# Will this change to a Trainium2 kernel pass its check?

The kernel runs 3 model parts in a row (pythia, gemma, granited) on the 8 cores of one Trainium2 chip. It is written with Tile and Bass and kept as a source tree under src/, which a build step joins into one file. The check builds it, runs it in the instruction-level simulator with the race detector on, and compares the outputs with a reference. The source before the change passes.

## The change

~~~diff
--- a/src/common/plan.py
+++ b/src/common/plan.py
@@ -67,7 +67,7 @@
     },
     "gemma": {
         "xT": (0, 1, 6), "k": (2,), "v": (3,), "rot": (7,), "q": (4, 5), "scores": (6,), "probs": (1,), "mix": (7,),
-        "gain": (2,), "warm": (4, 5, 5, 5), "row": (1,), "y": (2, 3), "mean_y": (0,), "mean_x": (6,), "x1T": (0, 7),
+        "gain": (2,), "warm": (3, 4, 5, 5, 5), "row": (1,), "y": (2, 3), "mean_y": (0,), "mean_x": (6,), "x1T": (0, 7),
         "r2": (6,), "unit": (4, 5, 2, 3), "unit_relay": (2, 3, 4, 5, 0, 1), "down": (6, 7), "mean_z": (0,),
     },
     "granited": {"s": (6,), "kt": (5, 0), "mm": (1, 2, 3), "small": (4,)},
--- a/src/gemma/down.py
+++ b/src/gemma/down.py
@@ -10,7 +10,12 @@
 ORDER = [(r, g, j) for some in (range(6), (6, 7)) for g in range(NG) for r in some for j in range(3)]
 def product(k, t):
     z = k.bank("down", [P, COLS])
-    accumulate(k.nc, z[:], [(k.hid[t, g][:, r, j, :], k.w_down[9 * r + 3 * g + j]) for r, g, j in ORDER])
+    pairs = [(k.hid[t, g][:, r, j, :], k.w_down[9 * r + 3 * g + j]) for r, g, j in ORDER]
+    first = len(ORDER) // 3 if t > 1 else len(ORDER)
+    accumulate(k.nc, z[:], pairs[:first], last=first == len(ORDER))
+    if t > 1:
+        finish(k, t - 2)
+        accumulate(k.nc, z[:], pairs[first:], first=False)
     my_share(k, t, "z", z[:])
     k.last_part = times(k.nc, k.zg[t % 2][:], z[:], k.g_m2[:])
 def finish(k, t):
@@ -32,11 +37,10 @@
     for t in range(NT):
         product(k, t)
         share(k, t, "z")
-        if t:
-            finish(k, t - 1)
-        else:
+        if t == 0:
             k.ex_hid.settle()
         yield
+    finish(k, NT - 2)
 def finish_last(k):
     finish(k, NT - 1)
 
--- a/src/gemma/heads.py
+++ b/src/gemma/heads.py
@@ -1,7 +1,7 @@
 from src.common.base import ACTF, P
 from src.common.exchange import open_block
 from src.common.handover import own_columns
-from src.common.matmul import accumulate, transposed
+from src.common.matmul import accumulate, keep_warm, transposed
 from src.common.order import run
 from src.common.softmax import exp_rows, masked_shift, scale_rows
 from src.gemma.config import CAP, COLS, NT, SCORE
@@ -17,6 +17,8 @@
     for g, engine in enumerate(("dve", "act", "dve")):
         transpose_x(k, 0, (g,), engine)
     input_stats(k, 0)
+def warm_up(k):
+    keep_warm(k, k.consts.ident, 20, P)
 def first_pair(k):
     for g, engine in enumerate(("dve", "act", "dve")):
         transpose_x(k, 1, (g,), engine)
--- a/src/schedule.py
+++ b/src/schedule.py
@@ -4,7 +4,7 @@
 from src.gemma import plan as gemma_plan
 from src.gemma.down import down, finish_last, next_rows, store_tile
 from src.gemma.gate_up import later_groups
-from src.gemma.heads import attention, first_pair, first_tile, k_and_v, open_kv, second_pair
+from src.gemma.heads import attention, first_pair, first_tile, k_and_v, open_kv, second_pair, warm_up
 from src.gemma.middle import first_group, output_projections
 from src.granited import loads as granited_loads
 from src.granited import plan as granited_plan
@@ -39,6 +39,7 @@
     k.loads.advance()
     open_kv(k)
     first_tile(k)
+    warm_up(k)
     run(parts)
     first_pair(k)
     k.loads.advance()
@@ -62,13 +63,13 @@
     run(tiles, 1)
     run(steps, 1)
     k.loads.advance(g.last_part)
-    store_tile(g, 0)
     run(tiles, 1)
     run(steps)
     k.loads.advance(g.last_part)
-    store_tile(g, 1)
+    store_tile(g, 0)
     run(tiles)
     k.loads.advance(g.last_part)
+    store_tile(g, 1)
     take_input(k, next_rows(g))
     k.behind_send[0, "mix"] = [lambda: finish_last(g)]
     k.behind_send[0, "x"], k.behind_send[1, "mix"] = [lambda: store_tile(g, 2)], [lambda: store_tile(g, 3)]
~~~

## Review

The diff changes product and down in src/gemma/down.py so that finish(k, t - 2) runs inside product between two parts of one accumulation. What do product, finish, finish_last and store_tile read and write, and which buffers are indexed by t % 2?

~~~text
$ cat -n src/gemma/down.py | sed -n '1,75p'
1	from src.common.base import F32, P
2	from src.common.exchange import open_block, row_halves
3	from src.common.handover import store
4	from src.common.matmul import accumulate
5	from src.common.vector import add_scaled, times
6	from src.gemma.config import COLS, D, NG, NT
7	from src.gemma.consts import row_gain
8	from src.gemma.oproj import my_share, scale, share
9	from src.gemma.plan import allocate_down
10	ORDER = [(r, g, j) for some in (range(6), (6, 7)) for g in range(NG) for r in some for j in range(3)]
11	def product(k, t):
12	    z = k.bank("down", [P, COLS])
13	    accumulate(k.nc, z[:], [(k.hid[t, g][:, r, j, :], k.w_down[9 * r + 3 * g + j]) for r, g, j in ORDER])
14	    my_share(k, t, "z", z[:])
15	    k.last_part = times(k.nc, k.zg[t % 2][:], z[:], k.g_m2[:])
16	def finish(k, t):
17	    add_scaled(k.nc, k.out_mine[t][:], k.zg[t % 2][:], scale(k, t, "z"), k.x1[:, t, :])
18	    rows = k.out_rows[t]
19	    if t:
20	        k.ex_out.root(rows, k.out_mine[t][:], lambda rank: rows[:, rank, :])
21	    else:
22	        k.ex_out.all_gather(row_halves(lambda rank, part: rows[part, rank, :], k.out_mine[t]), rows, 32)
23	def store_tile(k, t):
24	    store(k, k.nc.sync, slice(P * t, P * t + P), slice(0, D), k.out_rows[t][:].rearrange("p r c -> p (r c)"))
25	def next_rows(k):
26	    return k.out_rows[0][0:32].rearrange("p r c -> p (r c)")[:, 0:2048]
27	def down(k):
28	    allocate_down(k)
29	    k.map.free("xs")
30	    k.g_m2 = row_gain(k, k.map.tile("xs", "g_m2", [P, COLS], F32), 1)
31	    k.ex_out = open_block(k, "gemma_out", [k.rows["z"], *k.out_rows], 2 * NT, 6)
32	    for t in range(NT):
33	        product(k, t)
34	        share(k, t, "z")
35	        if t:
36	            finish(k, t - 1)
37	        else:
38	            k.ex_hid.settle()
39	        yield
40	def finish_last(k):
41	    finish(k, NT - 1)
~~~

The lines show zg[t % 2] written by times at line 15 and read by add_scaled at line 17; finish also sends through k.ex_out, and store_tile reads k.out_rows[t]. In src/schedule.py, named in the diff, how many tiles of down run before each store_tile, and what stands between them?

~~~text
$ cat -n src/schedule.py | sed -n '22,90p'
22	    k.loads = pythia_loads.batches(k)
23	    k.loads.advance()
24	    head(k)
25	    second(k)
26	    k.loads.advance()
27	    up_beside_attention(k)
28	    up_rest(k)
29	    return k
30	def pythia_to_gemma(program, p, ins, out):
31	    parts = pythia_down(p)
32	    run(parts, 1)
33	    k = gemma_plan.begin(program, ins, out)
34	    k.loads = gemma_loads.batches(k)
35	    k.loads.advance()
36	    run(parts, 1)
37	    k.x = p.y
38	    gemma_plan.allocate_attention(k)
39	    k.loads.advance()
40	    open_kv(k)
41	    first_tile(k)
42	    run(parts)
43	    first_pair(k)
44	    k.loads.advance()
45	    k_and_v(k)
46	    p.sums.settle()
47	    second_pair(k)
48	    return k
49	def gemma_stages(k):
50	    last = attention(k)
51	    output_projections(k, last)
52	    first_group(k)
53	def gemma_to_granited(program, g, ins, out):
54	    k = granited_plan.begin(program, ins, out)
55	    k.loads, k.keys_relay = granited_loads.batches(k), Relay(k, "keys", ("pe", "dve", "act"))
56	    load_small(k)
57	    later_groups(g)
58	    tiles, steps = down(g), prepare(k)
59	    run(tiles, 1)
60	    k.loads.advance(g.last_part)
61	    run(steps, 1)
62	    run(tiles, 1)
63	    run(steps, 1)
64	    k.loads.advance(g.last_part)
65	    store_tile(g, 0)
66	    run(tiles, 1)
67	    run(steps)
68	    k.loads.advance(g.last_part)
69	    store_tile(g, 1)
70	    run(tiles)
71	    k.loads.advance(g.last_part)
72	    take_input(k, next_rows(g))
73	    k.behind_send[0, "mix"] = [lambda: finish_last(g)]
74	    k.behind_send[0, "x"], k.behind_send[1, "mix"] = [lambda: store_tile(g, 2)], [lambda: store_tile(g, 3)]
75	    behind_attention(k, 0, first_attention(k))
76	    g.ex_out.settle()
77	    return k
78	def schedule(program, ins, outs):
79	    p = pythia_stages(program, ins["pythia"], outs[0])
80	    g = pythia_to_gemma(program, p, ins["gemma"], outs[1])
81	    gemma_stages(g)
82	    r = gemma_to_granited(program, g, ins["granited"], outs[2])
83	    for n in range(1, LAYERS):
84	        layer(r, n)
85	    for block in (r.ex, r.ex_rows):
86	        block.settle()
~~~

The lines show down advanced one tile at a time, so after the change finish(0) runs in the third tile, before share 2, and pythia's parts surround the new warm_up. The diff adds bank 3 to gemma's warm entry in src/common/plan.py; which banks does that file give per use, to gemma and to pythia?

~~~text
$ cat -n src/common/plan.py | sed -n '1,80p'
1	SBUF_BYTES = 212480
2	ALIGN = 32
3	def stack(at, **sizes):
4	    out = {}
5	    for name, size in sizes.items():
6	        assert size % ALIGN == 0, (name, size)
7	        out[name] = (at, size)
8	        at += size
9	    assert at <= SBUF_BYTES, (out, at)
10	    return out
11	REGIONS = {
12	    "shared": stack(210688, shared=1792),
13	    "pythia": {
14	        **stack(0, wup=51200, hmT=20480, head=89600),
15	        **stack(161280, att=28960, hid=10240, mix=3072, early=4480, late=2656),
16	        **stack(0, res=10560, part0=5120),
17	        **stack(16384, y=20480),
18	        **stack(64512, part1=5120, spare=4096),
19	        **stack(94720, dn=66560, recv=20480, sum=7680),
20	    },
21	    "gemma": {
22	        **stack(36864, w_qkv=18432, xT0=9216, xT1=9216, wo=9216, wr=9216, w0=24576, qkv=18432, mixT=16384, q=8192),
23	        **stack(184320, low=5920, att=12384),
24	        **stack(0, hid3=18432, hid0=18432, hid2=18432, hid1=18432),
25	        **stack(116736, h2=18432, w1=24576, w2=24576),
26	        **stack(190240, x1T=4096, mlp=8288, tok=928, first=2176, xs=2304, x1=2656),
27	        **stack(135168, down1=8064),
28	        **stack(159744, out=18432),
29	        **stack(82944, mine=5632),
30	    },
31	    "granited": {
32	        **stack(116736, kv_raw=4096, kv=4096, s0=8192, small=2048),
33	        **stack(143360, s1=8192, s2=8192),
34	        **stack(18432, s3=8192, s4=8192),
35	        **stack(55296, s5=8192, s6=8192),
36	        **stack(36864, s7=8192, s8=8192),
37	        **stack(73728, s9=8192),
38	        **stack(92160, s10=8192, s11=8192, s12=8192),
39	        **stack(135168, s13=8192),
40	        **stack(0, act=6144, xm=2048, gain=2048, recv2=3968, xt=1024),
41	        **stack(178176, recv=6144, const=18304),
42	        **stack(184320, gain_rows=4096),
43	        **stack(82944, rows=4096),
44	    },
45	}
46	LIVE = (
47	    "pythia: wup hmT head att hid mix early late",
48	    "pythia: wup hmT dn att hid mix early late",
49	    "pythia: res part0 y part1 spare dn recv sum hid mix late, gemma: w_qkv wo wr first",
50	    "pythia: res part0 y part1 spare recv sum late, gemma: w_qkv first xT0 wo wr w0 qkv mixT q att xs",
51	    "pythia: y, gemma: w_qkv first xT0 xT1 wo wr w0 qkv mixT q low att xs",
52	    "gemma: wo wr w0 h2 mixT low x1T mlp tok first xs x1 w2",
53	    "gemma: hid3 hid0 hid2 hid1 wo wr w0 h2 w1 w2 low x1T mlp tok first xs x1, shared: shared",
54	    "gemma: hid0 hid1 hid2 hid3 wo w0 down1 out mine tok first xs x1, granited: kv_raw kv s0 small s1 s2 const recv",
55	    "gemma: hid1 hid2 hid3 wo w0 down1 out mine tok first xs x1, granited: kv_raw kv s0 small s1 s2 s3 s4 const recv",
56	    "gemma: hid2 hid3 wo w0 down1 out mine tok first xs x1, granited: kv_raw kv s0 small s1 s2 s3 s4 s5 s6 const recv",
57	    "gemma: hid3 wo w0 down1 out mine tok first xs x1,"
58	    "granited: kv_raw kv s0 small s1 s2 s3 s4 s5 s6 s7 s8 const recv",
59	    "gemma: out mine tok first xs x1, granited: kv_raw kv s0 small s1 s2 s3 s4 s5 s6 s7 s8 s9 s10 s11 s12 s13 const"
60	    " recv act xm gain recv2 xt, shared: shared",
61	)
62	BANKS = {
63	    "pythia": {
64	        "warm": (3,), "ga": (6,), "rot": (2,), "norm": (4, 5, 6, 7), "norm3": (6, 7, 6), "qkv": (0, 1, 2, 3, 4, 5),
65	        "qkt": (0, 1, 5, 6), "scores": (2,), "probs": (3,), "values": (7,), "mix": (6,), "bup": (6,),
66	        "up": (4, 5, 0, 1), "down": (0, 1, 2, 3), "sums": (4, 5),
67	    },
68	    "gemma": {
69	        "xT": (0, 1, 6), "k": (2,), "v": (3,), "rot": (7,), "q": (4, 5), "scores": (6,), "probs": (1,), "mix": (7,),
70	        "gain": (2,), "warm": (4, 5, 5, 5), "row": (1,), "y": (2, 3), "mean_y": (0,), "mean_x": (6,), "x1T": (0, 7),
71	        "r2": (6,), "unit": (4, 5, 2, 3), "unit_relay": (2, 3, 4, 5, 0, 1), "down": (6, 7), "mean_z": (0,),
72	    },
73	    "granited": {"s": (6,), "kt": (5, 0), "mm": (1, 2, 3), "small": (4,)},
74	}
75	def check():
76	    for line in LIVE:
77	        used = []
78	        for part in line.split(","):
79	            layer, names = part.strip().split(":")
80	            used += [(*REGIONS[layer][name], f"{layer} {name}") for name in names.split()]
~~~

The import in src/gemma/down.py takes my_share, scale and share from src/gemma/oproj.py. Which banks and tiles do they use, and what does scale place on the engines?

~~~text
$ cat -n src/gemma/oproj.py | sed -n '1,70p'
1	from src.common.base import P
2	from src.common.matmul import accumulating, transposed
3	from src.common.norms import gain, rstd_pow, square_sum
4	from src.common.vector import add_scaled, times
5	from src.gemma.config import COLS, EPS, ROOT_D
6	MEANS = "yxz"
7	def my_share(k, t, n, values):
8	    i = MEANS.index(n)
9	    square_sum(k.nc, values, k.junk[:, 0 : values.shape[1]], ROOT_D, k.tok[t]["mine"][:, i : i + 1])
10	def share(k, t, n):
11	    nc, i = k.nc, MEANS.index(n)
12	    ps = k.bank("row", [1, P])
13	    nc.tensor.matmul(ps[:], k.tok[t]["mine"][:, i : i + 1], k.consts.ident32[:], start=True, stop=True)
14	    row = k.row[n][32 * t : 32 * t + 1, :]
15	    k.last_row = nc.scalar.copy(row, ps[:])
16	    block = k.ex_out if n == "z" else k.ex_mix
17	    block.everyone(k.rows[n][32 * t : 32 * t + 8, :], row, "R p q -> S (R p) q")
18	def output_projection(k, t):
19	    y = k.bank("y", [P, COLS])
20	    yield from accumulating(k.nc, y[:], [(k.mixT[t][:, i // 2, i % 2, :], k.wo[:, i, :]) for i in range(16)], (7,))
21	    my_share(k, t, "y", y[:])
22	    times(k.nc, k.yg[t][:], y[:], k.g_a2[:])
23	def scale(k, t, n):
24	    nc, eight = k.nc, slice(32 * t, 32 * t + 8)
25	    ps = k.bank("mean_" + n, [P, 1])
26	    nc.tensor.matmul(ps[:], k.rows[n][eight, :], k.consts.ones32[eight, 0:1], start=True, stop=True)
27	    r = k.tok[t]["r"][:, 2 * MEANS.index(n) : 2 * MEANS.index(n) + 2]
28	    nc.vector.tensor_scalar_add(r[:, 0:1], ps[:], EPS)
29	    rstd_pow(k, r[:, 1:2], r[:, 0:1])
30	    return r[:, 1:2]
31	def residual(k, t):
32	    r = scale(k, t, "y")
33	    add_scaled(k.nc, k.x1[:, t, :], k.yg[t][:], r, k.xs[:, t, :])
34	    my_share(k, t, "x", k.x1[:, t, :])
35	def mlp_input(k, t):
36	    nc = k.nc
37	    main = k.x1[:, t, 0:256].rearrange("p (m j) -> p j m", j=2)
38	    rest = k.x1[:, t, 256:288].rearrange("p (m j) -> p j m", j=2)
39	    ps = transposed(k, "x1T", [P, 2, P], [main[:, j, :] for j in range(2)])
40	    ps_rest = transposed(k, "x1T", [16, 2, P], [rest[:, j, :] for j in range(2)])
41	    a, b = k.x1T[t]
42	    for j in range(2):
43	        gain(nc, "dve", a[:, j, :], ps[:, j, :], k.gm[:, j : j + 1])
44	    k.ex_h.everyone(k.h_main[t][:].rearrange("p (R j) q -> p R j q", j=2), a[:], "R p j q -> S p R j q")
45	    for j in range(2):
46	        k.last_x1T = nc.vector.tensor_scalar_mul(b[:, j, :], ps_rest[:, j, :], k.gr[:, j : j + 1])
47	    k.ex_h.everyone(k.h_rest[t][:], b[:], "R i j q -> S (R i) j q")
48	def mlp_scale(k, t):
49	    r = scale(k, t, "x")
50	    gain(k.nc, "dve", k.diag[:], k.consts.ident32[:], r)
51	    yield
52	    ps = k.bank("r2", [P, P])
53	    k.nc.tensor.matmul(ps[:], k.consts.ones32[:], k.diag[:], start=True, stop=True)
54	    k.nc.vector.tensor_copy(k.r2[:, t, :], ps[:])
~~~

The plan gives gemma's warm the banks (4, 5, 5, 5), and lists bank 3 for v, y, unit and unit_relay; pythia's down has (0, 1, 2, 3); scale uses one matmul in the mean bank, one add on nc.vector and a call of rstd_pow. Where do the bank method, accumulate, keep_warm and the uses of the warm name stand in src?

~~~text
$ grep -rnE 'def bank|BANKS|keep_warm|def accumulate|def accumulating|"warm"|bank\("(down|v|k|sums|row|mean_)|def (open_block|everyone|root|all_gather|settle|store|run|behind)|behind_send|out_mine|out_rows|zg\b' src
src/pythia/sums.py:27:def store_rows(k, i):
src/pythia/down.py:22:    banks = [k.bank("down", [P, CW]) for _ in range(2)]
src/pythia/head.py:2:from src.common.matmul import keep_warm
src/pythia/head.py:13:    keep_warm(k, k.mask, n, T - P)
src/pythia/attention.py:23:        k.av[i] = k.bank("values", [P, HC, HD + 1])
src/schedule.py:73:    k.behind_send[0, "mix"] = [lambda: finish_last(g)]
src/schedule.py:74:    k.behind_send[0, "x"], k.behind_send[1, "mix"] = [lambda: store_tile(g, 2)], [lambda: store_tile(g, 3)]
src/gemma/down.py:12:    z = k.bank("down", [P, COLS])
src/gemma/down.py:15:    k.last_part = times(k.nc, k.zg[t % 2][:], z[:], k.g_m2[:])
src/gemma/down.py:17:    add_scaled(k.nc, k.out_mine[t][:], k.zg[t % 2][:], scale(k, t, "z"), k.x1[:, t, :])
src/gemma/down.py:18:    rows = k.out_rows[t]
src/gemma/down.py:20:        k.ex_out.root(rows, k.out_mine[t][:], lambda rank: rows[:, rank, :])
src/gemma/down.py:22:        k.ex_out.all_gather(row_halves(lambda rank, part: rows[part, rank, :], k.out_mine[t]), rows, 32)
src/gemma/down.py:23:def store_tile(k, t):
src/gemma/down.py:24:    store(k, k.nc.sync, slice(P * t, P * t + P), slice(0, D), k.out_rows[t][:].rearrange("p r c -> p (r c)"))
src/gemma/down.py:26:    return k.out_rows[0][0:32].rearrange("p r c -> p (r c)")[:, 0:2048]
src/gemma/down.py:31:    k.ex_out = open_block(k, "gemma_out", [k.rows["z"], *k.out_rows], 2 * NT, 6)
src/gemma/consts.py:3:from src.common.matmul import keep_warm, row_to_all
src/gemma/consts.py:20:    keep_warm(k, k.zeros, n, 256)
src/gemma/plan.py:82:    k.out_rows = m.tiles("out", "out_rows", NT, [P, N_CORES, COLS])
src/gemma/plan.py:83:    k.out_mine = m.tiles("mine", "out_mine", NT, [P, COLS])
src/gemma/plan.py:84:    k.zg = m.tiles("mine", "zg", 2, [P, COLS], F32)
src/gemma/qkv.py:36:    ps = k.bank("k", [P, 256])
src/gemma/qkv.py:46:    ps = k.bank("v", [P, 2, P])
src/gemma/oproj.py:12:    ps = k.bank("row", [1, P])
src/gemma/oproj.py:25:    ps = k.bank("mean_" + n, [P, 1])
src/common/handover.py:3:def store(k, queue, rows, cols, tile):
src/common/arena.py:2:from src.common.plan import ALIGN, BANKS, REGIONS, check
src/common/arena.py:15:    def bank(self, n, shape, dtype=F32, name="ps"):
src/common/arena.py:20:        self.arena, self.regions, self.banks = arena, REGIONS[layer], BANKS.get(layer, {})
src/common/arena.py:47:    def bank(self, use, shape, dtype=F32):
src/common/relay.py:24:def bank_pipeline(relay, name, steps, banks, read, emptied_read=()):
src/common/order.py:7:def run(steps, count=None):
src/common/order.py:20:    def run(self, n=None):
src/common/plan.py:62:BANKS = {
src/common/plan.py:64:        "warm": (3,), "ga": (6,), "rot": (2,), "norm": (4, 5, 6, 7), "norm3": (6, 7, 6), "qkv": (0, 1, 2, 3, 4, 5),
src/common/plan.py:70:        "gain": (2,), "warm": (4, 5, 5, 5), "row": (1,), "y": (2, 3), "mean_y": (0,), "mean_x": (6,), "x1T": (0, 7),
src/common/matmul.py:2:def accumulate(nc, out, pairs, first=True, last=True, **how):
src/common/matmul.py:9:def accumulating(nc, out, pairs, pauses=()):
src/common/matmul.py:32:def keep_warm(k, zeros, n, cols=512):
(56 lines in all)
~~~

The grep pointed to src/common/arena.py line 47 for bank, to src/common/matmul.py lines 2 and 32 for accumulate and keep_warm, and to out_mine as four tiles and zg as two in region mine. How does bank pick a PSUM tile?

~~~text
$ cat -n src/common/arena.py | sed -n '1,65p'
1	from src.common.base import BF16, BYTES, F32
2	from src.common.plan import ALIGN, BANKS, REGIONS, check
3	BANK_BYTES = 2048
4	def tile_bytes(shape, dtype):
5	    size = BYTES[dtype]
6	    for n in shape[1:]:
7	        size *= n
8	    return (size + ALIGN - 1) // ALIGN * ALIGN
9	def by_slice(steps, tiles):
10	    return [(tile, i) for (a, b), tile in zip(steps, tiles) for i in range(b - a)]
11	class Arena:
12	    def __init__(self, sbuf, psum):
13	        check()
14	        self.sbuf, self.psum, self.made = sbuf, psum, 0
15	    def bank(self, n, shape, dtype=F32, name="ps"):
16	        self.made += 1
17	        return self.psum.tile(list(shape), dtype, name=f"{name}_{self.made}", offset=n * BANK_BYTES)
18	class Map:
19	    def __init__(self, arena, layer):
20	        self.arena, self.regions, self.banks = arena, REGIONS[layer], BANKS.get(layer, {})
21	        self.used, self.turns = dict.fromkeys(self.regions, 0), {}
22	        self.calls = dict.fromkeys(self.banks, 0)
23	    def _reserve(self, region, name, size):
24	        start, room = self.regions[region]
25	        at = self.used[region]
26	        assert at + size <= room, (region, name, at, size, room)
27	        self.used[region] = at + size
28	        return start + at
29	    def tile(self, region, name, shape, dtype=BF16):
30	        at = self._reserve(region, name, tile_bytes(shape, dtype))
31	        return self.arena.sbuf.tile(list(shape), dtype, name=name, offset=at)
32	    def tiles(self, region, name, n, shape, dtype=BF16):
33	        return [self.tile(region, f"{name}{i}", shape, dtype) for i in range(n)]
34	    def turn(self, region, name, shape, dtype=BF16, n=2):
35	        size = tile_bytes(shape, dtype)
36	        if (region, name) not in self.turns:
37	            self.turns[region, name] = [self._reserve(region, name, n * size), size, 0]
38	        at, room, count = ring = self.turns[region, name]
39	        assert size <= room, (region, name, size, room)
40	        ring[2] += 1
41	        return self.arena.sbuf.tile(list(shape), dtype, name=name, offset=at + count % n * room)
42	    def free(self, *regions):
43	        for region in regions:
44	            self.used[region] = 0
45	            for key in [k for k in self.turns if k[0] == region]:
46	                del self.turns[key]
47	    def bank(self, use, shape, dtype=F32):
48	        banks = self.banks[use]
49	        n = banks[self.calls[use] % len(banks)]
50	        self.calls[use] += 1
51	        return self.arena.bank(n, shape, dtype, use)
~~~

The earlier grep pointed to src/common/matmul.py lines 2 and 32. What start and stop flags do accumulate's first and last arguments set, and what does keep_warm write, with which operand and bank?

~~~text
$ cat -n src/common/matmul.py | sed -n '1,50p'
1	from src.common.base import BF16, P
2	def accumulate(nc, out, pairs, first=True, last=True, **how):
3	    pairs = list(pairs)
4	    for n, (stationary, moving) in enumerate(pairs):
5	        ins = nc.tensor.matmul(
6	            out, stationary, moving, start=first and n == 0, stop=last and n == len(pairs) - 1, **how
7	        )
8	    return ins
9	def accumulating(nc, out, pairs, pauses=()):
10	    pairs = list(pairs)
11	    for n, (stationary, moving) in enumerate(pairs):
12	        nc.tensor.matmul(out, stationary, moving, start=n == 0, stop=n == len(pairs) - 1)
13	        if n in pauses:
14	            yield
15	def blockwise(nc, out, stationary, moving, first, last):
16	    return nc.tensor.matmul(out, stationary, moving, start=first, stop=last, skip_group_check=True)
17	def transposes(nc, outs, sources, ident):
18	    for out, source in zip(outs, sources, strict=True):
19	        ins = nc.tensor.transpose(out, source, ident)
20	    return ins
21	def transposed(k, use, shape, sources, ident=None):
22	    ps = k.bank(use, shape, BF16)
23	    transposes(k.nc, [ps[:, i, :] for i in range(shape[1])], sources, k.consts.ident[:] if ident is None else ident)
24	    return ps
25	def rows_to_columns(k, ps, rows, square):
26	    for i in range(rows.shape[1]):
27	        k.nc.tensor.matmul(ps[:, i, :], rows[:, i, :], k.consts.ident[square, square], start=True, stop=True)
28	def row_to_all(k, ps, row):
29	    k.nc.tensor.matmul(ps, k.consts.ones_row[:], row, start=True, stop=True)
30	def copy(nc, engine, out, source):
31	    return nc.vector.tensor_copy(out, source) if engine == "dve" else nc.scalar.copy(out, source)
32	def keep_warm(k, zeros, n, cols=512):
33	    ps = k.bank("warm", [P, cols])
34	    for _ in range(n):
35	        k.nc.tensor.matmul(ps[:], zeros[:, 0:P], zeros[:, 0:cols], start=True, stop=True)
~~~

The arena lines show bank taking the next entry of its tuple at a fixed PSUM offset, so the first warm use gets bank 3; accumulate passes start and stop only at the outer ends. The grep gave src/pythia/down.py line 22 as the down banks. Does pythia hold bank 3 open when warm_up runs?

~~~text
$ cat -n src/pythia/down.py | sed -n '1,60p'
1	from src.common.base import N_CORES, P
2	from src.common.matmul import accumulate
3	from src.common.relay import Relay, bank_pipeline
4	from src.pythia.attention import owns_rest
5	from src.pythia.config import CW, NF, NT
6	from src.pythia.sums import add_and_share, last_residual, open_sums, residuals, store_rows, sum_last
7	def down_matmuls(k, ps, i, c0, w):
8	    nc = k.nc
9	    ts, cs = slice(i * P, (i + 1) * P), slice(c0, c0 + w)
10	    pairs = [(k.mixT[:, j, ts], k.w_o[j][:, cs]) for j in range(2)]
11	    pairs += [(k.hid[f][:, ts], k.w_down[f][:, cs]) for f in range(NF)]
12	    accumulate(nc, ps, pairs[:-1], last=False)
13	    for arm in nc.tensor.switch_core_id(n=128):
14	        if owns_rest(arm.logical % N_CORES, i):
15	            accumulate(nc, ps, [(k.mixR[:, ts], k.w_o[2][:, cs])], first=False, last=False)
16	    return accumulate(nc, ps, pairs[-1:], first=False)
17	def down_group(k, n, g, part):
18	    chunks = [(a, CW) for a in range(0, g.n * CW, CW)]
19	    if g is k.groups[-1]:
20	        a, w = chunks.pop()
21	        chunks += [(a, w // 2), (a + w // 2, w // 2)]
22	    banks = [k.bank("down", [P, CW]) for _ in range(2)]
23	    steps = [
24	        (
25	            lambda ps, a=a, w=w: down_matmuls(k, ps[:, 0:w], g.i, g.c0 + a, w), "act",
26	            lambda ps, a=a, w=w: k.nc.scalar.copy(part[:, a : a + w], ps[:, 0:w]), [part] * (a == chunks[-1][0]),
27	        )
28	        for a, w in chunks
29	    ]
30	    bank_pipeline(k.down_relay, f"down{n}", steps, banks, [*k.w_down, *k.w_o, k.mixT, k.mixR, *k.hid])
31	def down(k):
32	    k.down_relay = Relay(k, "down", ("pe", "act"))
33	    k.rest_block.settle()
34	    open_sums(k)
35	    residuals(k)
36	    last_residual(k)
37	    yield
38	    parts = []
39	    for n, g in enumerate(k.groups):
40	        region = f"part{min(n, NT - 1) % 2}"
41	        if n in (2, 3):
42	            k.sums.release(parts[n - 2])
43	            k.map.free(region)
44	        parts.append(k.map.tile(region, f"parts{n}", [P, g.n * CW]))
45	        down_group(k, n, g, parts[n])
46	        g.sums.send(parts[n])
47	        if n:
48	            add_and_share(k, k.groups[n - 1])
49	        if n > 1:
50	            store_rows(k, n - 2)
51	    yield
52	    sum_last(k)
53	    store_rows(k, NT - 1)
~~~

The lines show the one bank pair of each down_group taken and used before the second yield, so the groups come earlier than warm_up only if they run in that part; run(parts, 1) twice precedes it. The diff moves sends of k.ex_out made by open_block, imported from src/common/exchange.py. How does a block count arrivals and free its slots?

~~~text
$ cat -n src/common/exchange.py | sed -n '1,80p'
1	import concourse.bass as bass
2	from src.common.base import GROUP, N_CORES
3	from src.common.routes import BY_XOR, TO_ROOT, arms, engines, route
4	RING = 59
5	class Exchange:
6	    def __init__(self, tc):
7	        self.tc, self.blocks = tc, []
8	def open_block(k, name, outs, arrivals, lanes, pile=False):
9	    blocks = k.exchange.blocks
10	    blocks.append(Block(k.exchange.tc, name, outs, arrivals, lanes, pile, first=not blocks))
11	    return blocks[-1]
12	class Block:
13	    def __init__(self, tc, name, outs, arrivals, lanes, pile, first):
14	        self.tc, self.pile = tc, pile
15	        n = RING if first else arrivals + lanes
16	        self.block = tc.collective(replica_groups=GROUP, shared_outs=[o[:] for o in outs], sems=n, stream=name)
17	        self.cc = self.block.__enter__()
18	        slots = list(self.cc.sems)[n - arrivals - lanes :]
19	        self.arrivals, self.lanes = slots[:arrivals], slots[arrivals:]
20	        self.unread = []
21	        self.expected = {}
22	    def arrival(self):
23	        sem = self.arrivals.pop(0)
24	        self.expected[id(sem)] = 0
25	        return sem
26	    def landed(self, sem, acquire):
27	        return self.cc.wait_inc(sem, self.expected.pop(id(sem)), acquire=[a[:] for a in acquire])
28	    def turn(self):
29	        self.lanes.append(self.lanes.pop(0))
30	    def _lane(self):
31	        lane = self.lanes[0]
32	        if not self.pile:
33	            self.turn()
34	            while any(u[0] is lane for u in self.unread):
35	                self.settle_oldest()
36	        return lane
37	    def settle_oldest(self):
38	        lane = self.unread[0][0]
39	        mine = [u for u in self.unread if u[0] is lane]
40	        self.unread = [u for u in self.unread if u[0] is not lane]
41	        count = sum(u[1] for u in mine)
42	        sources = [source for u in mine for source in u[2]]
43	        self.cc.wait_inc(lane, count, acquire_for_writing=sources, block_collective=True)
44	    def settle(self, keep=0):
45	        while len(self.unread) > keep:
46	            self.settle_oldest()
47	    def release(self, tile):
48	        while any(source.tensor.name == tile[:].tensor.name for u in self.unread for source in u[2]):
49	            self.settle_oldest()
50	    def _sent(self, lane, count, sources):
51	        if self.block is not None:
52	            self.block.__exit__(None, None, None)
53	            self.block = None
54	        self.unread.append((lane, count, sources))
55	    def broadcast(self, dst, src, to=None, **pattern):
56	        arrived, lane = to or self.arrivals.pop(0), self._lane()
57	        inc = self.cc.remote_dma_broadcast_einops(dst, src, remote_sem=arrived, local_sem=lane, **pattern)
58	        self._sent(lane, self.tc.nc.gpsimd.remote_dma_broadcast_local_sem_inc, [src])
59	        if to is None:
60	            self.cc.wait_inc(arrived, inc, acquire=[dst])
61	        else:
62	            self.expected[id(to)] += inc
63	    def everyone(self, dst, src, pattern):
64	        self.broadcast(dst, src, repeat=pattern)
65	    def direct(self, sends, landing, packets=None):
66	        arrived, lane = self.arrivals.pop(0), self._lane()
67	        due, sent = [], set()
68	        for rank, chip in arms(self.tc):
69	            due = due or arriving(sends, chip)
70	            mine = [(route(chip[rank], chip[to], mask), chip[to], dst, src) for to, mask, dst, src in sends(rank, chip)]
71	            self.cc.remote_dma_fused([transfer(*one, arrived, packets) for one in mine], local_sem=lane)
72	            sent.add(sum(engines(mask) for mask, *_ in mine))
73	            if len(set(due)) > 1 and due[rank]:
74	                self.cc.wait_inc(arrived, due[rank], acquire=[landing[:]])
75	        (count,) = sent
76	        self._sent(lane, count, [src for *_, src in mine])
77	        if len(set(due)) == 1:
78	            self.cc.wait_inc(arrived, due[0], acquire=[landing[:]])
79	    def to_mate(self, dst, src, landing):
80	        self.direct(lambda rank, chip: [(rank ^ 1, None, dst(rank), src(rank))], landing)
~~~

The lines give each send its own arrival semaphore, and six lanes taken in turn and settled when reused; the order of the sends within ex_out stays z0, z1, out 0, z2, out 1, z3, out 2, out 3. The first warm use takes bank 3: which calls reach src/gemma/consts.py line 20, and where do pipelines stand?

~~~text
$ grep -rnE 'warm|bank_pipeline\(|from src.gemma.consts|def (prepare|open_kv|k_and_v|transpose_x|allocate_attention)|\.ident\b|^NT|NT =|NT, |"kt"|"mm"|"small"' src
src/pythia/sums.py:7:from src.pythia.config import CW, D, NT, OT
src/pythia/sums.py:13:    k.y = m.tiles("y", "y", NT, [P, D])
src/pythia/down.py:30:    bank_pipeline(k.down_relay, f"down{n}", steps, banks, [*k.w_down, *k.w_o, k.mixT, k.mixR, *k.hid])
src/pythia/config.py:3:NT = T // P
src/pythia/head.py:2:from src.common.matmul import keep_warm
src/pythia/head.py:12:def warm(k, n):
src/pythia/head.py:13:    keep_warm(k, k.mask, n, T - P)
src/pythia/head.py:31:    warm(k, 6)
src/pythia/head.py:36:    warm(k, 11)
src/pythia/head.py:55:    warm(k, 4)
src/pythia/consts.py:4:from src.pythia.config import D, FQ, HD, KD, NF, NT, ROT, T
src/pythia/consts.py:9:    k.consts.ident
src/pythia/consts.py:34:        k.stream.beside(k.nc.gpsimd, k.angles[j * NT : (j + 1) * NT, :], rows)
src/pythia/consts.py:43:    k.cos2 = k.map.tile("early", "cos2", [P, NT, 2 * ROT], F32)
src/pythia/consts.py:44:    k.sin2 = k.map.tile("early", "sin2", [P, NT, 2 * ROT], F32)
src/pythia/consts.py:53:    ps = transposed(k, "bup", [P, 1, NF], [k.bup16[:]], k.consts.ident[:NF, :NF])
src/pythia/plan.py:4:from src.pythia.config import D, FQ, FU, HC, HD, KD, NF, NT, SPLIT, T
src/pythia/plan.py:12:    k.v = m.tile("att", "v", [P, NT, HC, HD + 1])
src/pythia/up.py:60:    bank_pipeline(Relay(k, "up", ("pe", "act")), "up", steps, banks, [*k.w_up, k.hmT], [k.bup])
src/pythia/attention.py:7:from src.pythia.config import FQ, HC, HD, NT, REST, SCALE, T
src/pythia/attention.py:19:    k.pt[i, h] = k.map.turn("att", "pt", [P, NT, P])
src/gemma/down.py:7:from src.gemma.consts import row_gain
src/gemma/down.py:31:    k.ex_out = open_block(k, "gemma_out", [k.rows["z"], *k.out_rows], 2 * NT, 6)
src/gemma/config.py:3:NT = 4
src/gemma/consts.py:3:from src.common.matmul import keep_warm, row_to_all
src/gemma/consts.py:19:def warm(k, n):
src/gemma/consts.py:20:    keep_warm(k, k.zeros, n, 256)
src/gemma/plan.py:4:from src.gemma.config import COLS, D, HD, KD, NG, NT, T
src/gemma/plan.py:15:    k.xs = m.tile("xs", "xs", [P, NT, COLS])
src/gemma/plan.py:23:def allocate_attention(k):
src/gemma/plan.py:29:    k.rot_raw = m.tile("qkv", "rot_raw", [P, 2, NT, P])
src/gemma/plan.py:31:    k.rot = m.tile("qkv", "rot", [P, 2, NT, P])
src/gemma/plan.py:37:    k.qT = m.tiles("q", "qT", NT, [P, 2, P])
src/gemma/plan.py:38:    k.mix = m.tiles("q", "mix", NT, [P, 2, P])
src/gemma/plan.py:39:    k.mixT = m.tiles("mixT", "mixT", NT, [P, N_CORES, 2, P])
src/gemma/plan.py:57:    k.yg = m.tiles("w2", "yg", NT, [P, COLS], F32)
src/gemma/plan.py:58:    k.h_main = m.tiles("h2", "h_main", NT, [P, 16, P])
src/gemma/plan.py:59:    k.h_rest = m.tiles("h2", "h_rest", NT, [P, 2, P])
src/gemma/plan.py:67:    k.x1 = m.tile("x1", "x1", [P, NT, COLS])
src/gemma/plan.py:69:    k.r2 = m.tile("mlp", "r2", [P, NT, P], F32)
(96 lines in all)
~~~

The lines showed NT = 4 in src/gemma/config.py and bank_pipeline at src/pythia/down.py line 30; the list was cut before all warm calls showed, so that part stays open. How does src/common/relay.py, found at line 24 by the earlier grep, hand banks 2 and 3 back to Tile before warm_up's new tile on bank 3?

~~~text
$ cat -n src/common/relay.py | sed -n '1,60p'
1	from contextlib import contextmanager
2	class Relay:
3	    def __init__(self, k, name, engines):
4	        nc = k.nc
5	        self.tc = k.tc
6	        self.queues = {"pe": nc.tensor, "dve": nc.vector, "act": nc.scalar}
7	        self.sems = {e: k.tc.alloc_semaphore(f"{name}_{e}") for e in engines}
8	    @contextmanager
9	    def section(self, name):
10	        self.counts, self.done = dict.fromkeys(self.sems, 0), {}
11	        with self.tc.tile_critical(name=name, done=self.done):
12	            yield self
13	            for engine in self.sems:
14	                if self.counts[engine]:
15	                    self.finished((self.sems[engine], self.counts[engine]), [])
16	    def signal(self, engine, ins):
17	        ins.then_inc(self.sems[engine], 1)
18	        self.counts[engine] += 1
19	        return self.sems[engine], self.counts[engine]
20	    def wait(self, engine, mark):
21	        self.queues[engine].wait_ge(*mark)
22	    def finished(self, mark, tiles):
23	        self.done.setdefault(mark, []).extend(t[:] for t in tiles)
24	def bank_pipeline(relay, name, steps, banks, read, emptied_read=()):
25	    out = []
26	    with relay.section(name):
27	        for n, (fill, engine, empty, tiles) in enumerate(steps):
28	            ps = banks[n % len(banks)]
29	            if n >= len(banks):
30	                relay.wait("pe", out[n - len(banks)])
31	            full = relay.signal("pe", fill(ps))
32	            relay.wait(engine, full)
33	            out.append(relay.signal(engine, empty(ps)))
34	            relay.finished(out[-1], tiles)
35	        for n in range(max(0, len(steps) - len(banks)), len(steps)):
36	            relay.finished(out[n], [banks[n % len(banks)]])
37	        relay.finished(full, read)
38	        relay.finished(out[-1], emptied_read)
~~~

Relay lines 35 and 36 mark each bank finished only at its emptying copy's count, so a new tile on bank 3 has a mark to wait for. Open remain the gemma callers of warm and a PE accumulation left open across another matmul: where in src/gemma do warm, the paused output_projection and scale's callers stand?

~~~text
$ grep -rnE 'warm\(|accumulating\(|output_projection|residual\(|mlp_scale\(|mlp_input\(|scale\(k, t|k\.rows =|k\.rows\[|k\.row =|"tok"|"first"|k\.v\b.*bank|bank\("|def (k_and_v|first_tile|first_pair|second_pair|open_kv)' src/gemma
src/gemma/down.py:12:    z = k.bank("down", [P, COLS])
src/gemma/down.py:17:    add_scaled(k.nc, k.out_mine[t][:], k.zg[t % 2][:], scale(k, t, "z"), k.x1[:, t, :])
src/gemma/down.py:31:    k.ex_out = open_block(k, "gemma_out", [k.rows["z"], *k.out_rows], 2 * NT, 6)
src/gemma/consts.py:13:    ps = k.bank("gain", [P, COLS])
src/gemma/consts.py:19:def warm(k, n):
src/gemma/consts.py:20:    keep_warm(k, k.zeros, n, 256)
src/gemma/plan.py:8:    k.ga_raw = m.tile("first", "ga_raw", [P, KD])
src/gemma/plan.py:9:    k.g2_raw = m.tile("first", "g2_raw", [1, 2, COLS])
src/gemma/plan.py:10:    k.gm_raw = m.tile("first", "gm_raw", [P, 2])
src/gemma/plan.py:11:    k.gr_raw = m.tile("first", "gr_raw", [16, 2])
src/gemma/plan.py:12:    k.junk = m.tile("first", "junk", [P, COLS])
src/gemma/plan.py:13:    k.sx, k.sx_eps, k.ra = (m.tile("first", name, [P, NT], F32) for name in ("sx", "sx_eps", "ra"))
src/gemma/plan.py:14:    k.ga = m.tile("first", "ga", [P, KD], F32)
src/gemma/plan.py:51:    k.row = {n: m.tile("low", f"row_{n}", [P, P], F32) for n in "yx"}
src/gemma/plan.py:52:    k.rows = {n: m.tile("low", f"rows_{n}", [P, P], F32) for n in "yx"}
src/gemma/plan.py:62:            "mine": m.tile("tok", f"mine{t}", [P, 8], F32),
src/gemma/plan.py:63:            "r": m.tile("tok", f"r{t}", [P, 8], F32),
src/gemma/plan.py:85:    k.row["z"], k.rows["z"] = m.tile("mine", "row_z", [P, P], F32), m.tile("mine", "rows_z", [P, P], F32)
src/gemma/middle.py:7:from src.gemma.oproj import mlp_input, mlp_scale, output_projection, residual, share
src/gemma/middle.py:9:def output_projections(k, a3):
src/gemma/middle.py:13:    warm(k, 14)
src/gemma/middle.py:14:    o0, o1, o2, o3 = (output_projection(k, t) for t in range(NT))
src/gemma/middle.py:26:    warm(k, 10)
src/gemma/middle.py:27:    residual(k, 0)
src/gemma/middle.py:30:    mlp_input(k, 0)
src/gemma/middle.py:32:    residual(k, 1)
src/gemma/middle.py:34:    warm(k, 12)
src/gemma/middle.py:36:    mlp_input(k, 1)
src/gemma/middle.py:37:    warm(k, 8)
src/gemma/middle.py:38:    residual(k, 2)
src/gemma/middle.py:42:    s0, s1, s2, s3 = (mlp_scale(k, t) for t in range(NT))
src/gemma/middle.py:46:    mlp_input(k, 2)
src/gemma/middle.py:48:    residual(k, 3)
src/gemma/middle.py:52:    mlp_input(k, 3)
src/gemma/qkv.py:36:    ps = k.bank("k", [P, 256])
src/gemma/qkv.py:37:    yield from accumulating(k.nc, ps[:], [(k.wk[:, c, :], k.xT[u][:, c, :]) for c in range(KD)], (8,))
src/gemma/qkv.py:46:    ps = k.bank("v", [P, 2, P])
src/gemma/qkv.py:55:    ps, cols = k.bank("q", [P, 2, P]), slice(P * (t % 2), P * (t % 2) + P)
src/gemma/qkv.py:58:        yield from accumulating(k.nc, ps[:, h, :], pairs, (8, 17)[: 2 - h])
src/gemma/heads.py:12:def open_kv(k):
(60 lines in all)
~~~

The grep put gemma's warm calls at src/gemma/middle.py lines 13, 26, 34 and 37, so those keep banks 4, 5, 5, 5 behind warm_up's bank 3, and showed other accumulations that pause in src/gemma/qkv.py. The prepare steps and the group check were not read. Does the changed kernel pass the check?

## Verdict

1. The change runs finish(t - 2) inside product(t), splits the down accumulation in two, delays two stores and adds warm_up.
2. zg: before, finish(t - 1) followed product(t). Now finish(0) and finish(1) read zg[0] and zg[1] before times in products 2 and 3 overwrites them (down.py lines 15 and 17); finish(2) and finish(3) read the new values. Closed.
3. Sends: ex_out keeps z0, z1, out 0, z2, out 1, z3, out 2, out 3. Each send takes its own arrival semaphore, and the six lanes turn in the same order (exchange.py). Closed within the block; the order against sends of the prepare steps was not read and stays open.
4. Memory: finish(3) already used mine, x1 and tok after all the steps, and plan.py's last LIVE line keeps these and out live. Each store still follows its finish. Closed.
5. Banks: down uses 6 and 7, mean_z uses 0, so the open sum is not touched; its start and stop stay at the outer ends. The gap after the second step already held a finish. The group check was not read; qkv.py and oproj.py pause accumulations likewise, which makes a refusal unlikely.
6. The heaviest risk is bank 3 at warm_up. pythia's down groups precede it, and relay.py lines 35 and 36 mark each bank finished at its emptying copy. The four older warm calls keep their banks. It likely comes out safe.

Forecast: passes.

## The check

~~~text
tile_stack_pythia_gemma_granited.py: 50 modules, 2488 lines
Relative error of output 0 in the simulator: 3.905e-03
Relative error of output 1 in the simulator: 6.765e-03
Relative error of output 2 in the simulator: 7.911e-03
1 passed
~~~

## What the pass rests on

The changed kernel passed, with errors of 3.905e-03, 6.765e-03 and 7.911e-03. The order of finish(t - 2) against times into zg[t % 2] in src/gemma/down.py is the candidate for what carries the change. How do the lines of product and of finish now stand?

~~~text
$ cat -n src/gemma/down.py | sed -n '8,48p'
8	from src.gemma.oproj import my_share, scale, share
9	from src.gemma.plan import allocate_down
10	ORDER = [(r, g, j) for some in (range(6), (6, 7)) for g in range(NG) for r in some for j in range(3)]
11	def product(k, t):
12	    z = k.bank("down", [P, COLS])
13	    pairs = [(k.hid[t, g][:, r, j, :], k.w_down[9 * r + 3 * g + j]) for r, g, j in ORDER]
14	    first = len(ORDER) // 3 if t > 1 else len(ORDER)
15	    accumulate(k.nc, z[:], pairs[:first], last=first == len(ORDER))
16	    if t > 1:
17	        finish(k, t - 2)
18	        accumulate(k.nc, z[:], pairs[first:], first=False)
19	    my_share(k, t, "z", z[:])
20	    k.last_part = times(k.nc, k.zg[t % 2][:], z[:], k.g_m2[:])
21	def finish(k, t):
22	    add_scaled(k.nc, k.out_mine[t][:], k.zg[t % 2][:], scale(k, t, "z"), k.x1[:, t, :])
23	    rows = k.out_rows[t]
24	    if t:
25	        k.ex_out.root(rows, k.out_mine[t][:], lambda rank: rows[:, rank, :])
26	    else:
27	        k.ex_out.all_gather(row_halves(lambda rank, part: rows[part, rank, :], k.out_mine[t]), rows, 32)
28	def store_tile(k, t):
29	    store(k, k.nc.sync, slice(P * t, P * t + P), slice(0, D), k.out_rows[t][:].rearrange("p r c -> p (r c)"))
30	def next_rows(k):
31	    return k.out_rows[0][0:32].rearrange("p r c -> p (r c)")[:, 0:2048]
32	def down(k):
33	    allocate_down(k)
34	    k.map.free("xs")
35	    k.g_m2 = row_gain(k, k.map.tile("xs", "g_m2", [P, COLS], F32), 1)
36	    k.ex_out = open_block(k, "gemma_out", [k.rows["z"], *k.out_rows], 2 * NT, 6)
37	    for t in range(NT):
38	        product(k, t)
39	        share(k, t, "z")
40	        if t == 0:
41	            k.ex_hid.settle()
42	        yield
43	    finish(k, NT - 2)
44	def finish_last(k):
45	    finish(k, NT - 1)
~~~

Line 17 runs finish(k, t - 2), which reads zg[t % 2], before line 20 writes that same tile for t. What does the check report when only this order is reversed, with the split sum, the send order and the buffer count left as they are?

NT is 4 and zg has two tiles, so products 0 and 2 share zg[0] and products 1 and 3 share zg[1]. The change delays finish(0) and finish(1) into products 2 and 3, which is safe because finish(t - 2) reads zg[t % 2] before times writes it for t. With finish moved behind times, finish(0) and finish(1) read the products of tiles 2 and 3, scaled for tiles 0 and 1. No race or deadlock is likely; values should be wrong.

~~~diff
--- a/src/gemma/down.py
+++ b/src/gemma/down.py
@@ -14,10 +14,11 @@
     first = len(ORDER) // 3 if t > 1 else len(ORDER)
     accumulate(k.nc, z[:], pairs[:first], last=first == len(ORDER))
     if t > 1:
-        finish(k, t - 2)
         accumulate(k.nc, z[:], pairs[first:], first=False)
     my_share(k, t, "z", z[:])
     k.last_part = times(k.nc, k.zg[t % 2][:], z[:], k.g_m2[:])
+    if t > 1:
+        finish(k, t - 2)
 def finish(k, t):
     add_scaled(k.nc, k.out_mine[t][:], k.zg[t % 2][:], scale(k, t, "z"), k.x1[:, t, :])
     rows = k.out_rows[t]
~~~

The kernel should build and run to the end without a race report; output 0 likely keeps 3.905e-03, and output 1 should fail the comparison with a large relative error, as rows of tiles 0 and 1 would be wrong.

~~~text
tile_stack_pythia_gemma_granited.py: 50 modules, 2489 lines
Relative error of output 0 in the simulator: 3.905e-03
Relative error of output 1 in the simulator: 4.818e-01
Relative error of output 2 in the simulator: 6.521e-01
E   AssertionError: relative error 4.818331e-01 > 2e-2 in output 1
E   assert 0.4818331143306288 < 0.02
1 failed
~~~

## Why

In src/gemma/down.py the two zg tiles are indexed by t % 2, so products 0 and 2 share zg[0], and products 1 and 3 share zg[1]. The changed kernel calls finish(0) inside product(2) and finish(1) inside product(3), each before times overwrites that zg tile, so both still read their own tile's product. Moving this call behind times, which also took it out from between the two parts of the sum, gave no race or deadlock message but an error of 4.818e-01 in output 1; output 0 stayed at 3.905e-03. The runs do not isolate the split accumulation, the later stores or warm_up's bank 3. In the versions that passed, finish(0) and finish(1) read zg before products 2 and 3 overwrote it; in the one that failed they came after.

Read before the verdict: src/gemma/down.py:1-75, src/schedule.py:22-90, src/common/plan.py:1-80, src/gemma/oproj.py:1-70, src/common/arena.py:1-65, src/common/matmul.py:1-50, src/pythia/down.py:1-60, src/common/exchange.py:1-80, src/common/relay.py:1-60.
